# Will this change to a Trainium2 kernel pass its check?

The kernel runs 3 model parts in a row (bertb, ebf, cerebras) on the 8 cores of one Trainium2 chip. It is written with Tile and Bass and kept as a source tree under src/, which a build step joins into one file. The check builds it, runs it in the instruction-level simulator with the race detector on, and compares the outputs with a reference. The source before the change passes.

## The change

~~~diff
--- a/src/bertb/attend_order.py
+++ b/src/bertb/attend_order.py
@@ -1,7 +1,6 @@
 from src.bertb import attend, project
 from src.bertb.attend import CHUNKS, N_KEY
 from src.bertb.config import SEG0, T
-from src.common import tables
 PIECES = [(c, u, piece) for c in range(len(CHUNKS)) for u in range(len(attend.units(c))) for piece in range(3)]
 EARLY = 18
 VALUES = [(c, i) for c in range(3) for i in range(project.CHUNKS[c][1] // 128)]
@@ -26,7 +25,6 @@
     nc.tensor.wait_ge(s.act, n.act)
     nc.tensor.wait_ge(s.dve, n.dve)
     nc.tensor.wait_ge(s.pool, 12)
-    tables.load(k, tables.LOG_EXP)
     nc.scalar.wait_ge(s.pe, n.pe)
     nc.vector.wait_ge(s.pe, n.pe)
     for edge in (slice(SEG0 - 4, SEG0), slice(T, T + 8)):
--- a/src/bertb/load.py
+++ b/src/bertb/load.py
@@ -2,13 +2,13 @@
 from src.bertb.config import D, SEG0, SEGS, WIN
 from src.bertb.plan import B_DOWN, B_O, PE_OUT
 def first(k):
-    load(k, k.nc.sync, 0, ("x0", "wk"))
-    load(k, k.nc.scalar, 1, ("x1", "wk", "wq", "x3", "wv"))
+    load(k, k.nc.sync, 0, ("x1", "wk"))
+    load(k, k.nc.scalar, 1, ("x0", "wk", "wq", "x2", "wv"))
     k.nc.sync.wait_ge(k.s.dve, 1)
     for i, name in enumerate("kqv"):
         b = bass.AP(k.ins[f"bertb_b_{name}"], 0, [[192, 1], [1, 192]])
         k.nc.sync.dma_start(out=k.t["rows0"][0:1, 192 * i : 192 * i + 192], in_=b).then_inc(k.s.first["row"], 16)
-    load(k, k.nc.sync, 0, ("wq", "x2", "x4", "wv"))
+    load(k, k.nc.sync, 0, ("wq", "x3", "x4", "wv"))
 def load(k, engine, half, names):
     tiles = k.ins["bertb_x"][:, :].rearrange("(t p) d -> p t d", p=128)
     for name in names:
--- a/src/bertb/plan.py
+++ b/src/bertb/plan.py
@@ -21,6 +21,7 @@
         ("gm_bm", [120, 2, D], BF16, 70208),
         ("pm", [128, 12], F32, 73280),
         ("nm", [128, 16], BF16, 73344),
+        ("bkq", [128, 3], F32, 73376),
         ("y0a", [128, 384], BF16, 73568),
         ("y0b", [120, D], BF16, 75104),
     ]
@@ -41,7 +42,7 @@
         ("tmp1", [120, D], F32, 29952),
     ]
     return A.table(arena, A.WORK, A.END, first + over_xs + ffn)
-PE_PROJECT, PE_ATTEND, PE_VEC, PE_OUT, PE_NORM, PE_UP, PE_DOWN, PE_END = 1, 17, 20, 23, 25, 29, 53, 58
+PE_PROJECT, PE_ATTEND, PE_VEC, PE_OUT, PE_NORM, PE_UP, PE_DOWN, PE_END = 1, 18, 21, 24, 26, 30, 54, 59
 ATT = {"sc": 48, "mx": 48, "nm": 16, "rw": 16, "rc": 5, "st": 50, "ex": 50, "av": 50, "mv": 5}
 B_KQV, B_O, B_DOWN = 0, 576, 1344
 def units(ins):
--- a/src/bertb/project.py
+++ b/src/bertb/project.py
@@ -1,10 +1,12 @@
 from concourse import bass
 from src.bertb.config import HALF, HEAD, SEG0, T
 from src.bertb.plan import B_KQV, PE_ATTEND
-from src.common.mm import accumulate
-from src.common.types import ACT, ALU
+from src.common import tables
+from src.common.mm import accumulate, warm
+from src.common.tally import Tally
+from src.common.types import ACT, ALU, U32
 CHUNKS = ((0, 512), (512, 512), (1024, 256))
-SELECT = 8
+ON_ACT = (1, 3, 5, 7)
 def frames(k, n):
     nc, s, t = k.nc, k.s, k.t
     nc.gpsimd.wait_ge(s.pool, n.pool)
@@ -17,67 +19,81 @@
     for name in ("ka", "kb"):
         nc.gpsimd.memset(t[name][64:65, :], 1.0).then_inc(s.pool, 1)
     return n._replace(pool=n.pool + 8)
-def select(k, n):
-    nc, s, par = k.nc, k.s, k.t["par"]
-    rows = k.t["rows0"][0:1, B_KQV : B_KQV + 576].rearrange("p (i c) -> p i c", i=3)
-    nc.vector.wait_ge(s.first["row"], 48)
-    nc.vector.wait_ge(s.dve, n.dve)
-    for i, (w, p) in enumerate([(rows, 1)] + [(k.t["wkqv"][:, i], 128) for i in range(3)]):
-        if i:
-            nc.vector.wait_ge(s.first["w" + "kqv"[i - 1]], 32)
-        nc.vector.tensor_scalar(w[:, :, 0:64], w[:, :, 0:64], par[0:p, 1:2], None, ALU.mult).then_inc(s.dve, 1)
-        nc.vector.wait_ge(s.dve, n.dve + 2 * i + 1)
-        nc.vector.scalar_tensor_tensor(w[:, :, 0:64], w[:, :, 128:192], par[0:p, 0:1], w[:, :, 0:64], ALU.mult, ALU.add).then_inc(s.dve, 1)
-def transposes(k, n, lo, hi):
-    nc, s, t = k.nc, k.s, k.t
-    for i in range(lo, hi):
-        bank = i % 4
-        nc.tensor.wait_ge(s.first[f"x{i // 2}"], 16)
-        if i >= 4:
-            nc.tensor.wait_ge(s.act if i % 2 else s.dve, (n.act if i % 2 else n.dve) + evacs(i - 4))
-        for c in range(6):
-            op = nc.tensor.transpose(k.arena.bank16(bank, 128, 128, 128 * c), t["xs"][:, i, 128 * c : 128 * c + 128], t["ident"][:])
-        op.then_inc(s.pe, 1)
-        src = k.arena.bank16(bank, 128, 768).rearrange("p (c q) -> p c q", c=6)
-        dst = t["xT"][:, :, 128 * i : 128 * i + 128]
-        pe = n.pe + i + 2 * (i // 4) + 1
-        if i % 2:
-            nc.scalar.wait_ge(s.pe, pe)
-            nc.scalar.copy(dst, src).then_inc(s.act, 1)
-        else:
-            nc.vector.wait_ge(s.pe, pe)
-            nc.vector.tensor_copy(dst, src).then_inc(s.dve, 1)
-def evacs(i):
-    return i // 2 + 1 + 2 * (i // 4) + (SELECT if i % 2 == 0 and i >= 4 else 0)
-def chunk(k, n, c):
-    nc, s, t = k.nc, k.s, k.t
+def emit(k, n):
+    y = Tally(k, n)
+    tables.load(k, tables.LOG_EXP)
+    k.nc.tensor.wait_ge(k.s.pool, 4)
+    warm(k, 6, 5)
+    tiles = {}
+    for i in range(4):
+        tile(k, y, tiles, i)
+    heads = {"row": select(k, y, k.t["rows0"][0:1, B_KQV : B_KQV + 576].rearrange("p (i c) -> p i c", i=3), ("row", 48))}
+    heads["k"] = select(k, y, k.t["wkqv"][:, 0], ("wk", 32))
+    columns = biases(k, y, heads["row"])
+    heads["q"] = select(k, y, k.t["wkqv"][:, 1], ("wq", 32))
+    for engine in (k.nc.scalar, k.nc.vector):
+        y.wait(engine, columns)
+    chunk(k, y, tiles, 0, 0, heads["k"])
+    chunk(k, y, tiles, 0, 1, heads["q"])
+    for i in range(4, 10):
+        tile(k, y, tiles, i)
+    chunk(k, y, tiles, 1, 0)
+    select(k, y, k.t["wkqv"][:, 2], ("wv", 32))
+    chunk(k, y, tiles, 1, 1)
+    chunk(k, y, tiles, 2, 0)
+    chunk(k, y, tiles, 2, 1)
+    assert y.n.pe == PE_ATTEND
+    return y.n
+def select(k, y, w, arrived):
+    rows, i, _ = w.shape
+    k.nc.vector.wait_ge(k.s.first[arrived[0]], arrived[1])
+    mask = k.t["par"][0:rows, 0:1].bitcast(U32).unsqueeze(1).broadcast_to([rows, i, 64])
+    y.wait(k.nc.vector, ("dve", y.n.dve))
+    return y.up("dve", k.nc.vector.copy_predicated(w[:, :, 0:64], mask, w[:, :, 128:192]))
+def biases(k, y, row):
+    nc, t = k.nc, k.t
+    y.wait(nc.tensor, row)
+    for j in range(2):
+        op = nc.tensor.matmul(
+            k.arena.bank(7, 128, 1, j), t["rows0"][:, B_KQV + 192 * j : B_KQV + 192 * j + 128], t["ones"][:, 0:1], start=True, stop=True
+        )
+    y.wait(nc.vector, y.up("pe", op))
+    y.up("dve", nc.vector.tensor_copy(t["bkq"][:, 0:2], k.arena.bank(7, 128, 2)))
+    return y.up("dve", nc.vector.tensor_scalar(t["bkq"][:, 2:3], k.arena.bank(7, 128, 1, 1), 0.125, None, ALU.mult))
+def tile(k, y, tiles, i):
+    nc, t = k.nc, k.t
+    bank = i % 4
+    nc.tensor.wait_ge(k.s.first[f"x{i // 2}"], 16)
+    if i >= 4:
+        y.wait(nc.tensor, tiles[i - 4])
+    for c in range(6):
+        op = nc.tensor.transpose(k.arena.bank16(bank, 128, 128, 128 * c), t["xs"][:, i, 128 * c : 128 * c + 128], t["ident"][:])
+    there = y.up("pe", op)
+    src = k.arena.bank16(bank, 128, 768).rearrange("p (c q) -> p c q", c=6)
+    dst = t["xT"][:, :, 128 * i : 128 * i + 128]
+    if i in ON_ACT:
+        y.wait(nc.scalar, there)
+        tiles[i] = y.up("act", nc.scalar.copy(dst, src))
+    else:
+        y.wait(nc.vector, there)
+        tiles[i] = y.up("dve", nc.vector.tensor_copy(dst, src))
+def chunk(k, y, tiles, c, j, weights=None):
+    nc, t = k.nc, k.t
     lo, size = CHUNKS[c]
-    done = min(4 * c + 4, 10)
-    for j in range(2):
-        g = 2 * c + j
-        if c == 0:
-            nc.tensor.wait_ge(s.dve, n.dve + 2 + 4 + 2 * j)
-        if j == 0:
-            nc.tensor.wait_ge(s.act, n.act + done // 2 + g)
-            nc.tensor.wait_ge(s.dve, n.dve + done // 2 + g + (SELECT if c else 0))
-        ps = k.arena.bank(4 + g % 4, 128, size)
-        accumulate(nc, ps, [(t["wkqv"][:, j, i, 0:128], t["xT"][:, i, lo : lo + size]) for i in range(6)], stop=False)
-        bias = t["rows0"][:, B_KQV + 192 * j : B_KQV + 192 * j + 128]
-        accumulate(nc, ps, [(bias, t["ones"][:, 0:size])], start=False).then_inc(s.pe, 1)
-        nc.vector.wait_ge(s.pe, n.pe + done + g + 1)
-        nc.scalar.wait_ge(s.pe, n.pe + done + g + 1)
-        a, b = (t["ka"], t["kb"]) if j == 0 else (t["qa"], t["qbn"])
-        scale = 0.125 if j else 1.0
-        nc.vector.tensor_scalar(a[0:64, lo : lo + size], ps[0:64], scale, None, ALU.mult).then_inc(s.dve, 1)
-        nc.scalar.activation(out=b[0:64, lo : lo + size], in_=ps[64:128], func=ACT.Copy, scale=scale).then_inc(s.act, 1)
-def emit(k, n):
-    k.nc.tensor.wait_ge(k.s.pool, 4)
-    for c in range(3):
-        transposes(k, n, 4 * c, min(4 * c + 4, 10))
-        if c == 0:
-            select(k, n._replace(dve=n.dve + 2))
-        chunk(k, n, c)
-    return n._replace(pe=n.pe + 16, act=n.act + 11, dve=n.dve + 11 + SELECT)
+    g = 2 * c + j
+    y.wait(nc.tensor, *[tiles[i] for i in range(lo // 128, (lo + size) // 128)], *([weights] if weights else []))
+    if g >= 4:
+        y.wait(nc.tensor, *tiles["out"][g - 4])
+    ps = k.arena.bank(4 + g % 4, 128, size)
+    there = y.up("pe", accumulate(nc, ps, [(t["wkqv"][:, j, i, 0:128], t["xT"][:, i, lo : lo + size]) for i in range(6)]))
+    y.wait(nc.vector, there)
+    y.wait(nc.scalar, there)
+    bias, a, b = t["bkq"], (t["ka"], t["qa"])[j][0:64, lo : lo + size], (t["kb"], t["qbn"])[j][0:64, lo : lo + size]
+    second = (0.125, ALU.mult) if j else (None, ALU.bypass)
+    out = [y.up("dve", nc.vector.tensor_scalar(a, ps[0:64], bias[0:64, j : j + 1], second[0], ALU.add, second[1]))]
+    scale = 0.125 if j else 1.0
+    out.append(y.up("act", nc.scalar.activation(out=b, in_=ps[64:128], func=ACT.Identity, bias=bias[64:128, 2 * j : 2 * j + 1], scale=scale)))
+    tiles.setdefault("out", []).append(out)
 def values(k, n, c, i):
     nc, s, t = k.nc, k.s, k.t
     lo, size = CHUNKS[c]
--- /dev/null
+++ b/src/common/tally.py
@@ -0,0 +1,16 @@
+class Tally:
+    def __init__(self, k, n):
+        self.s, self.n = k.s, n
+    def up(self, name, op):
+        self.n = self.n._replace(**{name: getattr(self.n, name) + 1})
+        op.then_inc(getattr(self.s, name), 1)
+        return name, getattr(self.n, name)
+    def wait(self, engine, *marks):
+        last = {}
+        for name, count in marks:
+            last[name] = max(count, last.get(name, 0))
+        for name, count in last.items():
+            engine.wait_ge(getattr(self.s, name), count)
+    def sem(self, mark):
+        return getattr(self.s, mark[0]), mark[1]
+
~~~

## Review

The diff rewrites src/bertb/project.py around a Tally counter, a bkq tile and copy_predicated. Starting from the diff's third file: how does the rest of src/bertb/plan.py place bkq at offset 73376?

~~~text
$ cat -n src/bertb/plan.py | sed -n '1,75p'
1	from concourse import bass
2	from src.bertb.config import D, HALF, LOC, T, WIDE
3	from src.common import arena as A
4	from src.common.stream import Unit, by_chunks
5	from src.common.types import BF16, F32
6	PAD = T + 8
7	def tensors(arena):
8	    first = [
9	        ("xs", [128, 10, D], BF16, 0),
10	        ("xT", [128, 6, PAD], BF16, 15360),
11	        ("wkqv", [128, 3, 6, 192], BF16, 30816),
12	        ("ka", [128, T], BF16, 42336),
13	        ("kb", [128, T], BF16, 44896),
14	        ("qa", [128, T], BF16, 47456),
15	        ("qbn", [64, PAD], BF16, 50016),
16	        ("qb", [128, 8 * HALF], BF16, 52608),
17	        ("vab", [128, 10, 2, 128], BF16, 54080),
18	        ("recv", [128, 8, WIDE], BF16, 59200),
19	        ("rows0", [128, 2112], BF16, 62272),
20	        ("own", [120, 2, D], BF16, 67136),
21	        ("gm_bm", [120, 2, D], BF16, 70208),
22	        ("pm", [128, 12], F32, 73280),
23	        ("nm", [128, 16], BF16, 73344),
24	        ("y0a", [128, 384], BF16, 73568),
25	        ("y0b", [120, D], BF16, 75104),
26	    ]
27	    over_xs = [
28	        ("pt", [128, 4, 512], BF16, 0),
29	        ("mixa", [64, PAD], BF16, 4096),
30	        ("send", [128, 8, LOC], BF16, 6688),
31	        ("rinv", [64, 512], F32, 9632),
32	        ("kept", [64, 2, 480], F32, 11680),
33	    ]
34	    ffn = [
35	        ("zhat0", [128, 384], BF16, 15392),
36	        ("zhat1", [120, D], BF16, 16896),
37	        ("x1T", [128, 6, WIDE], BF16, 18432),
38	        ("hidT", [128, 24, WIDE], BF16, 20736),
39	        ("tmp0", [128, 384], F32, 15392),
40	        ("gm_bm0", [128, 2, 384], BF16, 33024),
41	        ("tmp1", [120, D], F32, 29952),
42	    ]
43	    return A.table(arena, A.WORK, A.END, first + over_xs + ffn)
44	PE_PROJECT, PE_ATTEND, PE_VEC, PE_OUT, PE_NORM, PE_UP, PE_DOWN, PE_END = 1, 17, 20, 23, 25, 29, 53, 58
45	ATT = {"sc": 48, "mx": 48, "nm": 16, "rw": 16, "rc": 5, "st": 50, "ex": 50, "av": 50, "mv": 5}
46	B_KQV, B_O, B_DOWN = 0, 576, 1344
47	def units(ins):
48	    wo, up, down = ins["bertb_w_o"], ins["bertb_w_up"], ins["bertb_w_down"]
49	    lo, hi = slice(0, 64), slice(64, 128)
50	    out = []
51	    for h in range(2):
52	        a = bass.AP(wo, 128 * h * D, [[D, 64], [192 * D, 4], [1, D]])
53	        b = bass.AP(wo, 64 * D, [[D, 64], [192 * D, 4], [1, D]])
54	        out.append(Unit(f"bertb_wo{h}", [128, 4, D], [(lo, a), (hi, b)], PE_NORM))
55	    for b in range(4):
56	        src = up[:, 768 * b : 768 * b + 768].rearrange("(k p) n -> p k n", p=128)
57	        out.append(Unit(f"bertb_up{b}", [128, 6, 768], by_chunks(src, 3), PE_UP + 6 * b + 6))
58	    for b in range(4):
59	        src = down[768 * b : 768 * b + 768, :].rearrange("(k p) n -> p k n", p=128)
60	        out.append(Unit(f"bertb_down{b}", [128, 6, D], by_chunks(src, 3), PE_DOWN + b + 2))
61	    return out
~~~

Answer: nm starts at 73344 and holds 16 BF16 (32 bytes), so it ends at 73376; bkq takes 12 bytes to 73388, below y0a at 73568. No listed tile shares them. The diff's project.py hunk replaces counts by a Tally: what does the file, frames included, take as counts and banks?

~~~text
$ cat -n src/bertb/project.py | sed -n '1,80p'
1	from concourse import bass
2	from src.bertb.config import HALF, HEAD, SEG0, T
3	from src.bertb.plan import B_KQV, PE_ATTEND
4	from src.common.mm import accumulate
5	from src.common.types import ACT, ALU
6	CHUNKS = ((0, 512), (512, 512), (1024, 256))
7	SELECT = 8
8	def frames(k, n):
9	    nc, s, t = k.nc, k.s, k.t
10	    nc.gpsimd.wait_ge(s.pool, n.pool)
11	    for name in ("qa", "ka", "kb", "qb"):
12	        nc.gpsimd.memset(t[name][64:128, :], 0.0).then_inc(s.pool, 1)
13	    nc.gpsimd.wait_ge(s.pool, n.pool + 4)
14	    for head in range(2):
15	        nc.gpsimd.memset(t["vab"][:, :, head, HEAD:], 1.0).then_inc(s.pool, 1)
16	    nc.gpsimd.wait_ge(s.pool, n.pool + 6)
17	    for name in ("ka", "kb"):
18	        nc.gpsimd.memset(t[name][64:65, :], 1.0).then_inc(s.pool, 1)
19	    return n._replace(pool=n.pool + 8)
20	def select(k, n):
21	    nc, s, par = k.nc, k.s, k.t["par"]
22	    rows = k.t["rows0"][0:1, B_KQV : B_KQV + 576].rearrange("p (i c) -> p i c", i=3)
23	    nc.vector.wait_ge(s.first["row"], 48)
24	    nc.vector.wait_ge(s.dve, n.dve)
25	    for i, (w, p) in enumerate([(rows, 1)] + [(k.t["wkqv"][:, i], 128) for i in range(3)]):
26	        if i:
27	            nc.vector.wait_ge(s.first["w" + "kqv"[i - 1]], 32)
28	        nc.vector.tensor_scalar(w[:, :, 0:64], w[:, :, 0:64], par[0:p, 1:2], None, ALU.mult).then_inc(s.dve, 1)
29	        nc.vector.wait_ge(s.dve, n.dve + 2 * i + 1)
30	        nc.vector.scalar_tensor_tensor(w[:, :, 0:64], w[:, :, 128:192], par[0:p, 0:1], w[:, :, 0:64], ALU.mult, ALU.add).then_inc(s.dve, 1)
31	def transposes(k, n, lo, hi):
32	    nc, s, t = k.nc, k.s, k.t
33	    for i in range(lo, hi):
34	        bank = i % 4
35	        nc.tensor.wait_ge(s.first[f"x{i // 2}"], 16)
36	        if i >= 4:
37	            nc.tensor.wait_ge(s.act if i % 2 else s.dve, (n.act if i % 2 else n.dve) + evacs(i - 4))
38	        for c in range(6):
39	            op = nc.tensor.transpose(k.arena.bank16(bank, 128, 128, 128 * c), t["xs"][:, i, 128 * c : 128 * c + 128], t["ident"][:])
40	        op.then_inc(s.pe, 1)
41	        src = k.arena.bank16(bank, 128, 768).rearrange("p (c q) -> p c q", c=6)
42	        dst = t["xT"][:, :, 128 * i : 128 * i + 128]
43	        pe = n.pe + i + 2 * (i // 4) + 1
44	        if i % 2:
45	            nc.scalar.wait_ge(s.pe, pe)
46	            nc.scalar.copy(dst, src).then_inc(s.act, 1)
47	        else:
48	            nc.vector.wait_ge(s.pe, pe)
49	            nc.vector.tensor_copy(dst, src).then_inc(s.dve, 1)
50	def evacs(i):
51	    return i // 2 + 1 + 2 * (i // 4) + (SELECT if i % 2 == 0 and i >= 4 else 0)
52	def chunk(k, n, c):
53	    nc, s, t = k.nc, k.s, k.t
54	    lo, size = CHUNKS[c]
55	    done = min(4 * c + 4, 10)
56	    for j in range(2):
57	        g = 2 * c + j
58	        if c == 0:
59	            nc.tensor.wait_ge(s.dve, n.dve + 2 + 4 + 2 * j)
60	        if j == 0:
61	            nc.tensor.wait_ge(s.act, n.act + done // 2 + g)
62	            nc.tensor.wait_ge(s.dve, n.dve + done // 2 + g + (SELECT if c else 0))
63	        ps = k.arena.bank(4 + g % 4, 128, size)
64	        accumulate(nc, ps, [(t["wkqv"][:, j, i, 0:128], t["xT"][:, i, lo : lo + size]) for i in range(6)], stop=False)
65	        bias = t["rows0"][:, B_KQV + 192 * j : B_KQV + 192 * j + 128]
66	        accumulate(nc, ps, [(bias, t["ones"][:, 0:size])], start=False).then_inc(s.pe, 1)
67	        nc.vector.wait_ge(s.pe, n.pe + done + g + 1)
68	        nc.scalar.wait_ge(s.pe, n.pe + done + g + 1)
69	        a, b = (t["ka"], t["kb"]) if j == 0 else (t["qa"], t["qbn"])
70	        scale = 0.125 if j else 1.0
71	        nc.vector.tensor_scalar(a[0:64, lo : lo + size], ps[0:64], scale, None, ALU.mult).then_inc(s.dve, 1)
72	        nc.scalar.activation(out=b[0:64, lo : lo + size], in_=ps[64:128], func=ACT.Copy, scale=scale).then_inc(s.act, 1)
73	def emit(k, n):
74	    k.nc.tensor.wait_ge(k.s.pool, 4)
75	    for c in range(3):
76	        transposes(k, n, 4 * c, min(4 * c + 4, 10))
77	        if c == 0:
78	            select(k, n._replace(dve=n.dve + 2))
79	        chunk(k, n, c)
80	    return n._replace(pe=n.pe + 16, act=n.act + 11, dve=n.dve + 11 + SELECT)
~~~

The plan lines left open who else uses the names in the diff. Across src/, who calls the projection stage, tables.load, warm, and who reads par, ones, rows0 and the first semaphores?

~~~text
$ grep -rnE 'project\.|tables\.load|warm\(|"par"|"ones"|rows0|first\[|PE_ATTEND|PE_PROJECT|LOG_EXP|attend_order' src
src/ebf/norm_in.py:9:    norm.stats(nc, s, n.dve, n.pool, halves(x), t["stat"], LOC, 16, EPS, t["par"], shift=False)
src/ebf/norm_in.py:11:    warm(k, 5, 8)
src/ebf/hand.py:13:    norm.stats(nc, s, n.dve, n.pool, halves(x), t["stat"], m, 0, EPS, t["par"], shift=False)
src/ebf/hand.py:23:    warm(k, 2, 7)
src/ebf/mlp.py:11:    norm.stats(nc, s, n.dve, n.pool, x, t["stat"], OWN, 0, EPS, t["par"], shift=False)
src/ebf/mlp.py:47:        accumulate(nc, ps, [(t["ones"][:, 0:128], t["rows1"][:, B_DOWN + 384 * b : B_DOWN + 384 * b + 384])], start=False, stop=False)
src/ebf/project.py:43:        nc.tensor.wait_ge(s.first["row1"], 48)
src/ebf/project.py:47:    accumulate(nc, ps, [(t["ones"][:, 0:128], t["rows1"][:, B_V + 384 * b : B_V + 384 * b + 384])], stop=False)
src/ebf/merge.py:41:        nc.vector.tensor_scalar(t["pairT"][:, :, edge], t["pairT"][:, :, edge], t["par"][:, side : side + 1], None, ALU.mult).then_inc(s.dve, 1)
src/ebf/merge.py:51:        accumulate(nc, ps, [(t["ones"][:, 0:128], t["rows1"][:, B_MERGE + 384 * b : B_MERGE + 384 * b + 384])], start=False, stop=False)
src/ebf/merge.py:65:    tables.load(k, tables.SILU)
src/ebf/gate.py:32:    ones = k.t["ones"][:, 0:128]
src/ebf/gate.py:48:    accumulate(nc, var, [(t["sq"][:, c, :], t["ones"][:, 0:1]) for c in range(12)]).then_inc(s.pe, 1)
src/ebf/gate.py:52:    nc.gpsimd.tensor_tensor(t["var_g"][:, 1:2], t["var_g"][:, 0:1], t["par"][0:LOC, 4:5], ALU.pow).then_inc(s.pool, 1)
src/ebf/gate.py:75:        nc.vector.tensor_scalar(t["uT"][:, :, edge], t["uT"][:, :, edge], t["par"][:, side : side + 1], None, ALU.mult).then_inc(s.dve, 1)
src/ebf/plan.py:12:PE_ATTEND = PE_SCALE + 1
src/ebf/plan.py:13:PE_PROJECT = PE_ATTEND + 6
src/ebf/plan.py:14:PE_MERGE = PE_PROJECT + 9
src/ebf/plan.py:70:        return Unit(f"ebf_bias{b}", [LOC, 6, D], parts[0:2], PE_ATTEND + 2 + 4 * b, parts[2])
src/ebf/plan.py:80:        out.append(Unit(f"ebf_out{b}", [128, 6, D], by_chunks(rows("out", D * b, D * b + D), 3), PE_PROJECT + 3))
src/ebf/attend.py:68:    tables.load(k, tables.LOG_EXP)
src/ebf/load.py:6:        nc.sync.dma_start(out=pad[:, lo:hi], in_=pb[:, src : src + hi - lo]).then_inc(s.first["pbpad"], 16)
src/ebf/load.py:7:    nc.sync.wait_ge(s.first["pbpad"], 48)
src/ebf/load.py:12:        nc.sync.dma_start(out=k.t["rows1"][0:1, col : col + 768], in_=bass.AP(k.ins[name], 0, [[768, 1], [1, 768]])).then_inc(s.first["row1"], 16)
src/schedule.py:2:from src.bertb import attend_order, ffn, load, mix, norms, output, project
src/schedule.py:62:    n = project.frames(k, n)
src/schedule.py:63:    n = project.emit(k, n)
src/schedule.py:64:    n = project.half_of_b(k, n)
src/schedule.py:65:    n = attend_order.emit(k, n)
src/schedule.py:76:    stream.load(nc, s, [u for u in k.u.values() if 0 < u.after <= ebf_plan.PE_PROJECT])
src/schedule.py:90:    n = ebf_project.keys_values(k, n)
src/schedule.py:91:    ebf_project.send(k, n)
src/schedule.py:96:    n = ebf_project.queries(k, n)
src/schedule.py:106:    stream.load(k.nc, k.s, [u for u in k.u.values() if u.after > ebf_plan.PE_PROJECT])
src/schedule.py:132:    n = cer_project.emit(k, n)
src/common/mm.py:7:def warm(k, bank, n):
src/common/mm.py:9:        k.nc.tensor.matmul(k.arena.bank(bank, 128, 512), k.t["ident"][:], k.t["ones"][:], start=True, stop=True)
src/common/stream.py:37:            nc.sync.dma_start(out=p.tensor[p.third[0]], in_=p.third[1]).then_inc(s.first[p.name], 16)
src/common/stream.py:41:        engine.wait_ge(s.first[p.name], 16)
src/common/tables.py:1:LOG_EXP = "natural_log_exp_and_others"
(119 lines in all)
~~~

Answer: warm writes PSUM reading all 512 columns of ones (src/common/mm.py:9), and emit follows frames (src/schedule.py:62-63); the grep was cut, so readers of par are partly open. The diff's emit makes warm wait for pool 4. What does mm.py do around line 9 with banks, semaphores and accumulate?

~~~text
$ cat -n src/common/mm.py | sed -n '1,40p'
1	def accumulate(nc, out, pairs, start=True, stop=True, after=None):
2	    for i, (lhsT, rhs) in enumerate(pairs):
3	        op = nc.tensor.matmul(out, lhsT, rhs, start=start and i == 0, stop=stop and i == len(pairs) - 1)
4	        if after and i == 0:
5	            op.wait_op(after[0], after[1], "sem-ge")
6	    return op
7	def warm(k, bank, n):
8	    for _ in range(n):
9	        k.nc.tensor.matmul(k.arena.bank(bank, 128, 512), k.t["ident"][:], k.t["ones"][:], start=True, stop=True)
10	def pair(arena, bank, m):
11	    return arena.bank(bank, m, 1024).rearrange("p (b x) -> p b x", b=2)[:, :, 0:384]
12	def halves(ap):
13	    return ap.rearrange("p (b x) -> p b x", b=2)
14	def cols(vec, first, n):
15	    return [vec[:, first + i : first + i + 1] for i in range(n)]
~~~

Answer: warm takes no semaphore of its own (src/common/mm.py:7-9), so warm(k, 6, 5) reads ident and ones behind wait pool 4 and writes bank 6. Hazards so far: ones or ident unready at pool 4, par's mask bits, counts pe/act/dve/pool. Following par and ones from the diff: who fills them under src/common?

~~~text
$ grep -rnE 'par\b|ones|ident|rows0|memset|bkq|first =|bank16|LOG_EXP' src/common
src/common/mm.py:9:        k.nc.tensor.matmul(k.arena.bank(bank, 128, 512), k.t["ident"][:], k.t["ones"][:], start=True, stop=True)
src/common/transpose.py:2:def to_psum(nc, s, arena, x, ident, m, banks):
src/common/transpose.py:4:        op = nc.tensor.transpose(arena.bank16(banks[k // 3], 128, m, m * (k % 3)), x[0:m, 128 * k : 128 * k + 128], ident[0:m, 0:m])
src/common/transpose.py:9:        nc.vector.tensor_scalar(outs[k], arena.bank16(bank, 128, m, m * k), gain[k], bias[k], ALU.mult, ALU.add).then_inc(s.dve, 1)
src/common/transpose.py:12:        nc.scalar.activation(out=outs[k], in_=arena.bank16(bank, 128, m, m * (k - 3)), func=ACT.Identity, bias=bias[k], scale=gain[k]).then_inc(s.act, 1)
src/common/norm.py:4:def stats(nc, s, dve, pool, x, stat, m, base, eps, par, shift=True):
src/common/norm.py:10:    rstd(nc, s, dve + 3, pool, stat, m, base, eps, par)
src/common/norm.py:13:def rstd(nc, s, dve, pool, stat, m, base, eps, par):
src/common/norm.py:18:    nc.gpsimd.tensor_tensor(col(RSTD), col(VAR), par[0:m, 4:5], ALU.pow).then_inc(s.pool, 1)
src/common/arena.py:23:    def bank16(self, b, rows, cols, lo=0):
src/common/tables.py:1:LOG_EXP = "natural_log_exp_and_others"
src/common/consts.py:8:            ("ident", [128, 128], BF16, 0),
src/common/consts.py:10:            ("ones", [128, 512], BF16, 512),
src/common/consts.py:13:            ("par", [128, 8], F32, 3840),
src/common/consts.py:23:    nc.vector.memset(t["rows0"][:], 0.0).then_inc(s.dve, 1)
src/common/consts.py:24:    nc.vector.memset(t["vec_rows"][:], 0.0).then_inc(s.dve, 1)
src/common/consts.py:25:    nc.vector.memset(t["ones"][:], 1.0).then_inc(s.dve, 1)
src/common/consts.py:26:    nc.vector.memset(t["par"][:, 4:5], -0.5).then_inc(s.dve, 1)
src/common/consts.py:27:    nc.gpsimd.memset(t["ident"][:], 0.0).then_inc(s.pool, 1)
src/common/consts.py:28:    nc.gpsimd.memset(t["flip"][:], 0.0).then_inc(s.pool, 1)
src/common/consts.py:30:    for name, base, step, width in (("ident", 0, -1, 128), ("flip", -119, 1, 128)):
src/common/consts.py:34:    par, row, bit = t["par"], t["id_row"], t["bit"]
src/common/consts.py:42:    nc.tensor.matmul(index, t["ones"][0:1, 0:128], row[0:1, :], start=True, stop=True).then_inc(s.pe, 1)
src/common/consts.py:44:    nc.vector.tensor_copy(par[:, 0:1], index[:, 1:2]).then_inc(s.dve, 1)
src/common/consts.py:45:    nc.vector.tensor_scalar(par[:, 1:2], index[:, 1:2], -1.0, 1.0, ALU.mult, ALU.add).then_inc(s.dve, 1)
src/common/consts.py:46:    nc.vector.tensor_scalar(par[:, 2:3], index[:, 0:1], 0.5, None, ALU.is_gt).then_inc(s.dve, 1)
src/common/consts.py:47:    nc.vector.tensor_scalar(par[:, 3:4], index[:, 0:1], 6.5, None, ALU.is_lt).then_inc(s.dve, 1)
src/common/sems.py:18:FIRST = ("pid", "wk", "wq", "wv", "x0", "x1", "x2", "x3", "x4", "vec", "row", "rows0", "xpad", "own", "bcast", "bcast0", "pbpad", "row1", "row2", "vec2", "xs2", "ebf_bias0", "ebf_bias1")
src/common/vec.py:26:def transpose(nc, s, n, arena, rows, ident, vec, bank):
src/common/vec.py:30:        nc.tensor.transpose(arena.bank16(bank, 128, 128, 128 * i), rows[:, i, :], ident[:]).then_inc(s.pe, 1)
src/common/vec.py:32:    nc.vector.tensor_copy(vec[:], arena.bank16(bank, 128, 384)).then_inc(s.dve, 1)
~~~

Answer: ones is set by vector and counts in s.dve (src/common/consts.py:25), ident by gpsimd in s.pool (27); par[:, 0:1] is a copy of index[:, 1:2] (44). Does anything printed there make the tensor engine, which the diff gives warm(k, 6, 5) behind pool 4, wait for the ones memset, and what counts does it return?

~~~text
$ cat -n src/common/consts.py | sed -n '1,60p'
1	from concourse import bass
2	from src.common import arena as A
3	from src.common.types import ALU, BF16, F32, U32
4	def tensors(arena):
5	    return A.table(
6	        arena, A.CONST, A.DIAG,
7	        [
8	            ("ident", [128, 128], BF16, 0),
9	            ("flip", [128, 128], BF16, 256),
10	            ("ones", [128, 512], BF16, 512),
11	            ("vec", [128, 384], F32, 1536),
12	            ("vec_rows", [128, 3, 128], BF16, 3072),
13	            ("par", [128, 8], F32, 3840),
14	            ("pid", [128, 1], U32, 3872),
15	            ("id_row", [128, 2], BF16, 3904),
16	            ("bit", [128, 1], U32, 3936),
17	            ("stat", [128, 32], F32, 3968),
18	        ],
19	    )
20	def load_id(nc, s, t):
21	    nc.sync.dma_start(out=t["pid"][0:1], in_=bass.AP(nc.partition_id_tensor, 0, [[1, 1], [1, 1]])).then_inc(s.first["pid"], 16)
22	def emit(nc, s, n, arena, t):
23	    nc.vector.memset(t["rows0"][:], 0.0).then_inc(s.dve, 1)
24	    nc.vector.memset(t["vec_rows"][:], 0.0).then_inc(s.dve, 1)
25	    nc.vector.memset(t["ones"][:], 1.0).then_inc(s.dve, 1)
26	    nc.vector.memset(t["par"][:, 4:5], -0.5).then_inc(s.dve, 1)
27	    nc.gpsimd.memset(t["ident"][:], 0.0).then_inc(s.pool, 1)
28	    nc.gpsimd.memset(t["flip"][:], 0.0).then_inc(s.pool, 1)
29	    nc.gpsimd.wait_ge(s.pool, n.pool + 2)
30	    for name, base, step, width in (("ident", 0, -1, 128), ("flip", -119, 1, 128)):
31	        nc.gpsimd.affine_select(
32	            out=t[name][:], in_=t[name][:], compare_op=ALU.not_equal, fill=1.0, base=base, pattern=[[step, width]], channel_multiplier=1
33	        ).then_inc(s.pool, 1)
34	    par, row, bit = t["par"], t["id_row"], t["bit"]
35	    nc.vector.wait_ge(s.first["pid"], 16)
36	    nc.vector.tensor_copy(row[0:1, 0:1], t["pid"][0:1]).then_inc(s.dve, 1)
37	    nc.vector.tensor_scalar(bit[0:1], t["pid"][0:1], 1, None, ALU.bitwise_and).then_inc(s.dve, 1)
38	    nc.vector.wait_ge(s.dve, n.dve + 6)
39	    nc.vector.tensor_copy(row[0:1, 1:2], bit[0:1]).then_inc(s.dve, 1)
40	    nc.tensor.wait_ge(s.dve, n.dve + 7)
41	    index = arena.bank(7, 128, 2)
42	    nc.tensor.matmul(index, t["ones"][0:1, 0:128], row[0:1, :], start=True, stop=True).then_inc(s.pe, 1)
43	    nc.vector.wait_ge(s.pe, n.pe + 1)
44	    nc.vector.tensor_copy(par[:, 0:1], index[:, 1:2]).then_inc(s.dve, 1)
45	    nc.vector.tensor_scalar(par[:, 1:2], index[:, 1:2], -1.0, 1.0, ALU.mult, ALU.add).then_inc(s.dve, 1)
46	    nc.vector.tensor_scalar(par[:, 2:3], index[:, 0:1], 0.5, None, ALU.is_gt).then_inc(s.dve, 1)
47	    nc.vector.tensor_scalar(par[:, 3:4], index[:, 0:1], 6.5, None, ALU.is_lt).then_inc(s.dve, 1)
48	    return n._replace(pe=n.pe + 1, pool=n.pool + 4, dve=n.dve + 11)
~~~

Answer: tensor waits s.dve n.dve+7 at consts.py:40, beyond the ones memset, and ident's affine_select is within the four pool increments; par[:, 0:1] receives bit 0 of the id. PE gets one increment, DVE eleven. From schedule.py:62-65: what precedes and follows project.emit?

~~~text
$ cat -n src/schedule.py | sed -n '28,90p'
28	        t = early | late
29	        shapes = {"y0": [1280, 768], "y1": [768, 768], "y1_all": [256, 768], "xpad": [264, 768], "pbpad": [12, ebf_plan.PB]}
30	        dram = {name: nc.dram_tensor(f"{name}_rows", shape, BF16) for name, shape in shapes.items()}
31	        k = Kernel(nc, sems.alloc(tc), t, {}, arena, ins, dram)
32	        d0, d1 = k.s.done
33	        first = [x[:] for x in early.values()] + [arena.psum[:]] + [dram[x][:] for x in ("y1", "y1_all", "xpad", "pbpad")]
34	        with tc.tile_critical(name="bertb_ebf", done={(d0, 1): [dram["y0"][:]], (d0, 2): first}):
35	            first_loads(k)
36	            pid = nc.sync.partition_id()
37	            k.u.update(stream.place(arena, bertb_plan.units(ins) + ebf_plan.units(ins, dram["pbpad"], pid) + cer_plan.units(ins, pid)))
38	            first += [u.tensor[:] for u in k.u.values()]
39	            n = bertb(k, pid)
40	            n = ebf(k, n, pid)
41	        store(nc, tc, pid, [(outs[0][:, :], dram["y0"][:, :])])
42	        last = [x[:] for name, x in late.items() if name != "y2_all0"] + [t[name][:] for name in cer_plan.FROM_BEFORE]
43	        last += [u.tensor[:] for u in k.u.values() if u.name.startswith("cerebras")] + [arena.psum[:], dram["y1_all"][:]]
44	        with tc.tile_critical(name="cerebras", done={(d1, 1): [dram["y1"][:]], (d1, 2): [t["y2_all0"][:]], (d1, 3): last}):
45	            cerebras(k, n, pid)
46	        pairs = [(outs[2][128 * i : 128 * i + 128, :], t[f"y2_all{i}"][:]) for i in range(2)]
47	        store(nc, tc, pid, [(outs[1][:, :], dram["y1"][:, :])] + pairs)
48	def first_loads(k):
49	    consts.load_id(k.nc, k.s, k.t)
50	    load.first(k)
51	def bertb(k, pid):
52	    nc, s, t = k.nc, k.s, k.t
53	    n = consts.emit(nc, s, Counts(), k.arena, t)
54	    early = [u for u in k.u.values() if not u.after]
55	    stream.load(nc, s, early[:6])
56	    load.rows_sync(k)
57	    load.own_sync(k, pid)
58	    stream.load(nc, s, early[6:])
59	    vec.load(nc, s, k.ins, t["vec_rows"])
60	    cer_load.columns(k, pid)
61	    ebf_load.position_bias(k)
62	    n = project.frames(k, n)
63	    n = project.emit(k, n)
64	    n = project.half_of_b(k, n)
65	    n = attend_order.emit(k, n)
66	    n = ffn.pads(k, n)
67	    n = mix.send_segs(k, n)
68	    n = mix.send_rest(k, n)
69	    padded = n.pool
70	    n = ffn.zero_rows(k, n)
71	    load.late_sync(k)
72	    ebf_load.rows(k, n.pool)
73	    ffn.residual(k)
74	    n = vec.transpose(nc, s, n, k.arena, t["vec_rows"], t["ident"], t["vec"], 4)
75	    n = ffn.project(k, n, padded)
76	    stream.load(nc, s, [u for u in k.u.values() if 0 < u.after <= ebf_plan.PE_PROJECT])
77	    projected = n.pe
78	    n = norms.norm_a(k, n)
79	    exchange.grant(k, "kv_free", pe=projected)
80	    normed = n.dve
81	    n = taps.gate(k, n)
82	    n = taps.merge(k, n)
83	    before_up = n
84	    ffn.up(k, n, normed)
85	    n = ffn.down(k, before_up)
86	    n = norms.norm_m1(k, n, bertb_plan.PE_DOWN + 1)
87	    return taps.select(k, n)
88	def ebf(k, n, pid):
89	    n = norm_in.emit(k, n)
90	    n = ebf_project.keys_values(k, n)
~~~

Answer: consts.emit, vec.load, cer_load.columns and ebf_load.position_bias precede project.emit (src/schedule.py:53-63), so tiles of other stages may be live then. The gap 73376-73568 that bkq enters needs its other residents: which tile tables in src/ list offsets from 70000 to 75999?

~~~text
$ grep -rnE '\], (BF16|F32|U32|I32|[A-Z0-9]+), (6[0-9]|7[0-9])[0-9]{3}\)|def table|^ *[A-Z_, ]+ = [0-9]{3,}|A\.(WORK|END)|s\.(act|pe|dve|pool), [0-9]+|\[\"[a-z0-9_]+\"\] = \(' src
src/ebf/config.py:1:D = 768
src/ebf/config.py:9:CH = 1536
src/ebf/hand.py:22:    op.then_inc(s.pe, 1)
src/ebf/hand.py:25:    nc.vector.tensor_copy(t["hand_own"][:].rearrange("p c q -> p (c q)"), k.arena.bank16(0, 128, 6 * m)).then_inc(s.dve, 1)
src/ebf/mlp.py:14:    nc.scalar.copy(halves(t["x2"][:]), x).then_inc(s.act, 1)
src/ebf/mlp.py:55:    op.then_inc(s.pe, 1)
src/ebf/mlp.py:58:    nc.vector.tensor_copy(t["y1"][:, 0:384], pair(k.arena, 6, OWN)[:, 0]).then_inc(s.dve, 1)
src/ebf/mlp.py:60:    nc.scalar.copy(t["y1"][:, 384:], pair(k.arena, 6, OWN)[:, 1]).then_inc(s.act, 1)
src/ebf/project.py:15:    nc.vector.tensor_copy(out, src[:, :, :, 4:36]).then_inc(s.dve, 1)
src/ebf/project.py:30:    accumulate(nc, ps, [(w[:, c, 128 * m : 128 * m + 128], t["haT"][:, c, :]) for c in range(6)], after=free).then_inc(s.pe, 1)
src/ebf/project.py:34:        nc.scalar.activation(out=dst, in_=own(ps), func=ACT.Identity, bias=bias).then_inc(s.act, 1)
src/ebf/project.py:37:        nc.vector.tensor_scalar(dst, own(ps), bias, None, ALU.add).then_inc(s.dve, 1)
src/ebf/project.py:48:    accumulate(nc, ps, [(t["ha_own"][:, c, :], w.tensor[:, c, part]) for c in range(6)], start=False).then_inc(s.pe, 1)
src/ebf/project.py:52:        nc.scalar.copy(dst, src).then_inc(s.act, 1)
src/ebf/project.py:55:        nc.vector.tensor_copy(dst, src).then_inc(s.dve, 1)
src/ebf/project.py:76:        accumulate(nc, ps, [(w.tensor[:, c, 128 * m : 128 * m + 128], t["haT"][:, c, :]) for c in range(6)], after=free).then_inc(s.pe, 1)
src/ebf/project.py:78:        nc.scalar.activation(out=t["qT"][:, m, 0:LOC], in_=ps, func=ACT.Identity, bias=bias[m], scale=0.125).then_inc(s.act, 1)
src/ebf/merge.py:16:            op.then_inc(s.pe, 1)
src/ebf/merge.py:19:    nc.vector.tensor_copy(flat(0), k.arena.bank16(0, 128, 3 * LOC)).then_inc(s.dve, 1)
src/ebf/merge.py:21:    nc.scalar.copy(flat(1), k.arena.bank16(1, 128, 3 * LOC)).then_inc(s.act, 1)
src/ebf/merge.py:30:        accumulate(nc, ps, [(weights(c), near(t["mixT1"][:, c, :])) for c in range(6)], after=free).then_inc(s.pe, 1)
src/ebf/merge.py:34:            nc.scalar.activation(out=dst, in_=ps, func=ACT.Identity, bias=bias[m]).then_inc(s.act, 1)
src/ebf/merge.py:37:            nc.vector.tensor_scalar(dst, ps, bias[m], None, ALU.add).then_inc(s.dve, 1)
src/ebf/merge.py:41:        nc.vector.tensor_scalar(t["pairT"][:, :, edge], t["pairT"][:, :, edge], t["par"][:, side : side + 1], None, ALU.mult).then_inc(s.dve, 1)
src/ebf/merge.py:56:        op.then_inc(s.pe, 1)
src/ebf/merge.py:60:            nc.scalar.copy(out, k.arena.bank(g, 128, 4 * OWN).rearrange("p (c q) -> p c q", c=4)).then_inc(s.act, 1)
src/ebf/merge.py:63:            nc.vector.tensor_copy(out, k.arena.bank(g, 128, 4 * OWN).rearrange("p (c q) -> p c q", c=4)).then_inc(s.dve, 1)
src/ebf/merge.py:74:    op.then_inc(s.pe, 1)
src/ebf/gate.py:33:    accumulate(k.nc, k.arena.bank(4, 128, LOC), [(ones, k.t["uT"][:, c, :]) for c in range(12)]).then_inc(k.s.pe, 1)
src/ebf/gate.py:39:    nc.vector.tensor_scalar(t["mean_g"][:], k.arena.bank(4, 128, LOC), 1.0 / CH, None, ALU.mult).then_inc(s.dve, 1)
src/ebf/gate.py:41:    nc.vector.tensor_tensor(t["cT"][:], t["uT"][:], everywhere(t["mean_g"][:]), ALU.subtract).then_inc(s.dve, 1)
src/ebf/gate.py:43:    nc.vector.tensor_tensor(t["sq"][:], t["cT"][:], t["cT"][:], ALU.mult).then_inc(s.dve, 1)
src/ebf/gate.py:48:    accumulate(nc, var, [(t["sq"][:, c, :], t["ones"][:, 0:1]) for c in range(12)]).then_inc(s.pe, 1)
src/ebf/gate.py:50:    nc.vector.tensor_scalar(t["var_g"][:, 0:1], var, 1.0 / CH, EPS, ALU.mult, ALU.add).then_inc(s.dve, 1)
src/ebf/gate.py:52:    nc.gpsimd.tensor_tensor(t["var_g"][:, 1:2], t["var_g"][:, 0:1], t["par"][0:LOC, 4:5], ALU.pow).then_inc(s.pool, 1)
src/ebf/gate.py:54:    nc.vector.tensor_scalar(t["diag_g"][:], t["ident"][0:LOC, 0:LOC], t["var_g"][:, 1:2], None, ALU.mult).then_inc(s.dve, 1)
src/ebf/gate.py:59:    accumulate(nc, rstd, [(t["ones_f"][0:LOC, :], t["diag_g"][:])]).then_inc(s.pe, 1)
src/ebf/gate.py:61:    nc.vector.tensor_tensor(t["cT"][:], t["cT"][:], everywhere(rstd), ALU.mult).then_inc(s.dve, 1)
src/ebf/gate.py:69:        nc.vector.tensor_scalar(t["uT"][:, c, :], t["cT"][:, c, :], gain[c], bias[c], ALU.mult, ALU.add).then_inc(s.dve, 1)
src/ebf/gate.py:71:        nc.scalar.activation(out=t["uT"][:, c, :], in_=t["cT"][:, c, :], func=ACT.Identity, bias=bias[c], scale=gain[c]).then_inc(s.act, 1)
(206 lines in all)
~~~

That listing was cut before any offset table, so residents of the gap above nm (73376-73568, src/bertb/plan.py:23-24) are not shown. Which tile entries in src/ start between 72000 and 73999, and where do the arena constants WORK, CONST, DIAG and END stand?

~~~text
$ grep -rnE ', 7[23][0-9]{3}\)|^ *(WORK|CONST|DIAG|END)\b.*=|^[A-Z, ]*(WORK|END)[A-Z, ]*=|copy_predicated|, arena, A\.|A\.table\(|load_act|InstLoad|wait_ge\(.*, [0-9]+\)$' src
src/ebf/output.py:2:SENDS = 3
src/ebf/hand.py:7:    nc.gpsimd.wait_ge(s.tx, 112)
src/ebf/project.py:43:        nc.tensor.wait_ge(s.first["row1"], 48)
src/ebf/project.py:58:    nc.gpsimd.wait_ge(s.tx, 48)
src/ebf/plan.py:23:    diagonals = A.table(arena, A.DIAG, A.WORK, [("dg7", [128, 12, 7, 128], BF16, 0), ("dg3", [128, 12, 3, 128], BF16, 21504)])
src/ebf/plan.py:24:    return diagonals | A.table(
src/ebf/attend.py:22:        nc.tensor.wait_ge(s.rx[f"key{h // 6}"], 16)
src/ebf/attend.py:59:        nc.tensor.wait_ge(s.rx[f"val{h // 6}"], 16)
src/ebf/load.py:7:    nc.sync.wait_ge(s.first["pbpad"], 48)
src/common/arena.py:5:CONST = BASE + N_SLOT * SLOT
src/common/arena.py:7:DIAG = CONST + CONST_BYTES
src/common/arena.py:9:WORK = DIAG + DIAG_BYTES
src/common/arena.py:10:END = 229344
src/common/stream.py:41:        engine.wait_ge(s.first[p.name], 16)
src/common/tables.py:5:    k.nc.scalar.preload_act_table_set(name)
src/common/consts.py:5:    return A.table(
src/common/consts.py:35:    nc.vector.wait_ge(s.first["pid"], 16)
src/common/vec.py:19:    nc.sync.wait_ge(s.dve, 2)
src/common/vec.py:28:    nc.tensor.wait_ge(s.first["vec2"], 64)
src/cerebras/mlp.py:14:END = {"pe": 24, "act": 26, "dve": 22, "pool": 4}
src/cerebras/mlp.py:19:    nc.vector.wait_ge(s.rx["row2" + "ab"[i]], 16)
src/cerebras/mlp.py:99:    nc.tensor.wait_ge(s.rx["sum2" + "ab"[i]], 16)
src/cerebras/project.py:18:    nc.tensor.wait_ge(s.rx["hand"], 16)
src/cerebras/project.py:20:    nc.vector.wait_ge(s.rx["hand"], 16)
src/cerebras/plan.py:16:    return A.table(
src/cerebras/plan.py:25:    return A.table(
src/cerebras/fold.py:30:    nc.vector.wait_ge(s.first["row2"], 64)
src/cerebras/load.py:37:    k.nc.sync.wait_ge(k.s.rx["seg2"], 16)
src/cerebras/out.py:10:    nc.tensor.wait_ge(s.first["xs2"], 16)
src/cerebras/out.py:16:        nc.tensor.wait_ge(s.rx["mix2a" if i == 0 else "mix2b"], 16)
src/bertb/mix.py:6:    nc.gpsimd.wait_ge(s.att["mv"], 2)
src/bertb/mix.py:10:    nc.gpsimd.wait_ge(s.att["mv"], 3)
src/bertb/mix.py:16:    nc.gpsimd.wait_ge(s.att["mv"], 4)
src/bertb/mix.py:20:    nc.gpsimd.wait_ge(s.att["mv"], 5)
src/bertb/attend_order.py:28:    nc.tensor.wait_ge(s.pool, 12)
src/bertb/output.py:2:SENDS = 5
src/bertb/project.py:23:    nc.vector.wait_ge(s.first["row"], 48)
src/bertb/project.py:27:            nc.vector.wait_ge(s.first["w" + "kqv"[i - 1]], 32)
src/bertb/project.py:35:        nc.tensor.wait_ge(s.first[f"x{i // 2}"], 16)
src/bertb/project.py:74:    k.nc.tensor.wait_ge(k.s.pool, 4)
(51 lines in all)
~~~

Answer: END is 229344 and table loading is scalar preload_act_table_set (src/common/tables.py:5); the 40 of 51 lines shown name no ebf or cerebras tile starting at 72000-73999. Open: longer tiles reaching the gap, and names deleted by the diff. Which tiles in src/ start from 58000 to 79999, and who uses SELECT or evacs?

~~~text
$ grep -rnE '^ +\("[a-z0-9_]+", .*(5[89]|6[0-9]|7[0-9])[0-9]{3}\)|SELECT|evacs|def columns|cols_|_BYTES =' src
src/ebf/plan.py:40:            ("ones_f", [128, 128], F32, 74592),
src/ebf/plan.py:48:            ("key_own", [128, 6, OWN], BF16, 58496),
src/ebf/plan.py:49:            ("value_own", [OWN, D], BF16, 59648),
src/ebf/plan.py:51:            ("x2", [OWN, D], BF16, 65792),
src/ebf/plan.py:52:            ("xhat2", [OWN, D], BF16, 67328),
src/ebf/plan.py:55:            ("y1", [OWN, D], BF16, 61184),
src/ebf/plan.py:56:            ("hand_all", [128, 8, 6, 32], BF16, 62720),
src/ebf/plan.py:58:            ("sel", [LOC, 128], BF16, 74336),
src/ebf/plan.py:59:            ("ha_own", [128, 6, 128], BF16, 68672),
src/ebf/plan.py:61:            ("hand_own", [128, 6, 32], BF16, 58496),
src/common/arena.py:6:CONST_BYTES = 4096
src/common/arena.py:8:DIAG_BYTES = 30720
src/cerebras/plan.py:50:            ("y2", [128, 2, COLS], BF16, 60064),
src/cerebras/load.py:6:def columns(k, pid):
src/bertb/project.py:7:SELECT = 8
src/bertb/project.py:37:            nc.tensor.wait_ge(s.act if i % 2 else s.dve, (n.act if i % 2 else n.dve) + evacs(i - 4))
src/bertb/project.py:50:def evacs(i):
src/bertb/project.py:51:    return i // 2 + 1 + 2 * (i // 4) + (SELECT if i % 2 == 0 and i >= 4 else 0)
src/bertb/project.py:62:            nc.tensor.wait_ge(s.dve, n.dve + done // 2 + g + (SELECT if c else 0))
src/bertb/project.py:80:    return n._replace(pe=n.pe + 16, act=n.act + 11, dve=n.dve + 11 + SELECT)
src/bertb/plan.py:18:        ("recv", [128, 8, WIDE], BF16, 59200),
src/bertb/plan.py:19:        ("rows0", [128, 2112], BF16, 62272),
src/bertb/plan.py:20:        ("own", [120, 2, D], BF16, 67136),
src/bertb/plan.py:21:        ("gm_bm", [120, 2, D], BF16, 70208),
src/bertb/plan.py:22:        ("pm", [128, 12], F32, 73280),
src/bertb/plan.py:23:        ("nm", [128, 16], BF16, 73344),
src/bertb/plan.py:24:        ("y0a", [128, 384], BF16, 73568),
src/bertb/plan.py:25:        ("y0b", [120, D], BF16, 75104),
~~~

The diff's select calls vector copy_predicated with a U32 view of par broadcast over BF16 data. Printed so far: par is F32 (src/common/consts.py:13) with bit 0 of the id in column 0. Which rules on mask type does lib/concourse state for copy_predicated?

~~~text
$ grep -rnE 'copy_predicated|CopyPredicated' lib/concourse
(library or docs, not printed)
~~~

Answer: the tile listing shows ha_own, 1536 bytes from 68672, ending at 70208, and nothing in the bkq gap; SELECT and evacs stay in project.py. The copy_predicated grep gave its argument order, output, mask, data, and an operation record at lib/concourse/hw_laws/hw_laws_generated.py:730. Does that record restrict mask or data types?

~~~text
$ cat -n lib/concourse/hw_laws/hw_laws_generated.py | sed -n '726,785p'
(library or docs, not printed)
~~~

Answer: the record at lines 730-742 holds timing fields, so a mask or data type restriction stays open. Half_of_b and the attention loop were not read. The open question for the check is whether the new select and Tally waits run clean and match the reference.

## Verdict

1. The change folds K/Q biases into evacuation through bkq, replaces the arithmetic select by copy_predicated, adds warm matmuls, and counts through Tally.
2. Warm: mm.py:9 reads ident and ones. Tensor already waits s.dve n.dve+7 (consts.py:40), past the ones memset; pool 4 covers ident (27-33). Bank 6 is rewritten later by the same tensor queue.
3. Memory: nm ends at 73344+32=73376; bkq ends at 73388, below y0a at 73568 (plan.py:23-24).
4. Bank 7: the bias matmuls wait for the row select; chunk g=3 waits for tiles 4-7, of which vector evacuates 4 and 6, after both bkq writes. Chunks 4 and 5 wait for the outputs of 0 and 1.
5. Counts: PE is 1+10+1+6=18=PE_ATTEND. The later PE constants move by one. DVE and ACT totals come from Tally.
6. Order: row loading needs s.dve 1, met by consts.py:23; the x and weight increments still total 16 and 32. No cycle appears in the lines read.
7. Values: scaled Q is 0.125*(ps+b) on vector and 0.125*ps+0.125*b on scalar, the same.
8. The risk that weighs most is copy_predicated: par column 0 is F32 0 or 1 (consts.py:44), so its bits are zero or nonzero. Type rules for a U32 mask over BF16 data, half_of_b and the attention loop stay open; they likely hold.

Forecast: passes.

## The check

~~~text
tile_stack_bertb_ebf_cerebras.py: 49 modules, 2193 lines
Relative error of output 0 in the simulator: 3.541e-03
Relative error of output 1 in the simulator: 5.658e-03
Relative error of output 2 in the simulator: 6.468e-03
1 passed
~~~

## What the pass rests on

The check printed 1 passed, with relative errors 3.541e-03, 5.658e-03 and 6.468e-03, so the copy_predicated call and the Tally counts ran clean. The change moves the K/Q biases into bkq, which vector writes and scalar reads in chunk. Is the scalar wait on columns in emit the order that protects that read?

In emit of src/bertb/project.py both engines wait for columns, the DVE count of the last bkq write. Scalar reads bkq as the activation bias in chunk. Without its wait, scalar has the PE count of chunk 0, j=0; that matmul waits for the tiles and for heads["k"], whose increment precedes the two bkq writes. Neither wait orders the bkq writes before the first activation, so the race detector should report a write by vector against a read by scalar on bkq. Vector keeps its wait.

~~~diff
--- a/src/bertb/project.py
+++ b/src/bertb/project.py
@@ -31,7 +31,7 @@
     heads["k"] = select(k, y, k.t["wkqv"][:, 0], ("wk", 32))
     columns = biases(k, y, heads["row"])
     heads["q"] = select(k, y, k.t["wkqv"][:, 1], ("wq", 32))
-    for engine in (k.nc.scalar, k.nc.vector):
+    for engine in (k.nc.vector,):
         y.wait(engine, columns)
     chunk(k, y, tiles, 0, 0, heads["k"])
     chunk(k, y, tiles, 0, 1, heads["q"])
~~~

Data race: the race detector should raise RaceCondition on bkq, between a vector write in biases and the scalar activation in chunk, in src/bertb/project.py. The build itself should go through.

~~~text
tile_stack_bertb_ebf_cerebras.py: 49 modules, 2193 lines
E   concourse.bass_interp.WorkerRaceCondition: Worker process crashed during simulation: 1 (exit code 1), 2 (exit code 1), 3 (exit code 1), 4 (exit code 1), 5 (exit code 1), 6 (exit code 1), 7 (exit code 1), 8 (exit code 1)
E   Worker 1 raised bass_rust.RaceCondition: Single-core race (core 0)
E   READ(timed_kernel/bkq_119) without proper synchronization with prior op WRITE(timed_kernel/bkq_119) which is DVE instruction #16, but this READ is only synchronized with DVE instructions through #15.
E   Prior Instruction I-411 : DVE TensorCopy wait:S[pe]>=6 out=[dt.float32@timed_kernel/bkq_119_set:[[3, 128], [1, 2]]] in=[dt.float32@psum_set+3584:[[4096, 128], [1, 2]]]  update:S[dve]++1 layer=timed_kernel
E   Current Instruction I-428 : ACT Activation wait:S[pe]>=7 out=[dt.bfloat16@timed_kernel/kb_108_set:[[1280, 64], [1, 512]]] in=[dt.float32@psum_set+264192:[[4096, 64], [1, 512]], dt.float32@timed_kernel/bkq_119_set+192:[[3, 64], [1, 1]], 1, 0] func=ActivationFunctionType.Identity  update:S[act]++1 layer=timed_kernel
E   Prior WRITE AP: PhysicalAccessPattern(ap=[[3, 128], [1, 2]], offset=0, dtype=dt.float32, dynamic_ap_info=None, memref='timed_kernel/bkq_119', memsetref='timed_kernel/bkq_119_set', shape_register=None, bass_ap=None)
E   Current READ AP: PhysicalAccessPattern(ap=[[3, 64], [1, 1]], offset=192, dtype=dt.float32, dynamic_ap_info=None, memref='timed_kernel/bkq_119', memsetref='timed_kernel/bkq_119_set', shape_register=None, bass_ap=None)
E   Shadow view of prior WRITE:110
E   Shadow view of current READ:135
E   Prior Instruction Traceback:
E     File "test_sim_stack_bertb_ebf_cerebras.py", line 1161, in test_tile_stack_bertb_ebf_cerebras
E       _rtest()
E     File "test_sim_stack_bertb_ebf_cerebras.py", line 867, in test_tile_stack_bertb_ebf_cerebras
E       _ret = tile_stack_bertb_ebf_cerebras_kernel(tc, ins, outs)
E     File "src/main.py:15, in tile_stack_bertb_ebf_cerebras_kernel
E       schedule__run(tc, ins, outs)
E     File "src/schedule.py:39, in schedule__run
E       n = schedule__bertb(k, pid)
E     File "src/schedule.py:63, in schedule__bertb
E       n = bertb_project__emit(k, n)
E     File "src/bertb/project.py:32, in bertb_project__emit
E       columns = bertb_project__biases(k, y, heads["row"])
E     File "src/bertb/project.py:61, in bertb_project__biases
E       y.up("dve", nc.vector.tensor_copy(t["bkq"][:, 0:2], k.arena.bank(7, 128, 2)))
E   Current Instruction Traceback:
E     File "test_sim_stack_bertb_ebf_cerebras.py", line 1161, in test_tile_stack_bertb_ebf_cerebras
E       _rtest()
E     File "test_sim_stack_bertb_ebf_cerebras.py", line 867, in test_tile_stack_bertb_ebf_cerebras
E       _ret = tile_stack_bertb_ebf_cerebras_kernel(tc, ins, outs)
E     File "src/main.py:15, in tile_stack_bertb_ebf_cerebras_kernel
E       schedule__run(tc, ins, outs)
E     File "src/schedule.py:39, in schedule__run
E       n = schedule__bertb(k, pid)
E     File "src/schedule.py:63, in schedule__bertb
E       n = bertb_project__emit(k, n)
E     File "src/bertb/project.py:36, in bertb_project__emit
E       bertb_project__chunk(k, y, tiles, 0, 0, heads["k"])
E     File "src/bertb/project.py:95, in bertb_project__chunk
E       out.append(y.up("act", nc.scalar.activation(out=b, in_=ps[64:128], func=common_types__ACT.Identity, bias=bias[64:128, 2 * j : 2 * j + 1], scale=scale)))
E   caused by RuntimeError: in instruction I-428: OpDebugInfo(OpDebugInfoData { op_name: None, tensorizer_id: None, filename: Some("tile_stack_bertb_ebf_cerebras.py"), lineno: Some(460), bass_funcname: Some("bertb_project__chunk"), kernel_name: Some("test_tile_stack_bertb_ebf_cerebras:timed_kernel"), 
E   (The other workers' errors are in this exception's `raised`, and on stderr.)
1 failed
~~~

## Why

In src/bertb/project.py, vector writes the K and Q biases into bkq in biases, and scalar reads them in chunk as the activation bias. The loop in emit makes both engines wait for columns, the DVE count of the last bkq write. With scalar's wait removed and vector's kept, the run raised RaceCondition on bkq: the first chunk's activation was synchronized with DVE only through instruction 15, while the TensorCopy into bkq is instruction 16. With both waits, the check passed. The runs do not isolate vector's wait, the Tally counts, the bank reuse or the warm matmuls.

To carry away: in the failing run, scalar's wait on a PE count did not cover a bkq write that tensor had not waited for; with scalar also waiting for the DVE count, the check passed.

Read before the verdict: src/bertb/plan.py:1-75, src/bertb/project.py:1-80, src/common/mm.py:1-40, src/common/consts.py:1-60, src/schedule.py:28-90, lib/concourse/hw_laws/hw_laws_generated.py:726-785.
